# Will this change to a Trainium2 kernel pass its check?

The kernel runs 3 model parts in a row (vith, stable3, phimoe) on the 8 cores of one Trainium2 chip. It is written with Tile and Bass and kept as a source tree under src/, which a build step joins into one file. The check builds it, runs it in the instruction-level simulator with the race detector on, and compares the outputs with a reference. The source before the change passes.

## The change

~~~diff
--- a/src/common/rank0.py
+++ b/src/common/rank0.py
@@ -9,11 +9,11 @@
 class Rank0:
     def __init__(self, env):
         self.env, self.waiting = env, []
-    def publish(self, out, mine, first, tiles):
+    def publish(self, out, mine, first, tiles, col=0):
         env, (rows, width) = self.env, mine.shape
         env.arena.count += 1
         whole = env.nc.dram_tensor(f"rows_{env.arena.count}", [CORES * rows, width], BF16)
-        to = out[128 * first:128 * (first + tiles), :].rearrange("(i r b) d -> r i b d", r=CORES, b=16)
+        to = out[128 * first:128 * (first + tiles), col:col + width].rearrange("(i r b) d -> r i b d", r=CORES, b=16)
         with env.tc.collective(replica_groups=GROUPS, shared_outs=[whole[:, :]], sems=1, stream=f"rank0.{env.arena.count}") as cc:
             for arm in env.tc.SwitchCoreId([POOL], n=ARMS):
                 rank = arm.logical % CORES
--- a/src/phimoe/config.py
+++ b/src/phimoe/config.py
@@ -1,5 +1,9 @@
 TOKENS, DIM, KT = 256, 2048, 16
-EXPERTS, FF, FT, FW = 2, 448, 4, 112
+EXPERTS, FF = 2, 448
+CHUNK, CHUNKS = 64, TOKENS // 64
 EPS = 1e-6
 OWN = 32
+FT = 7
+HALVES = 2
+HALF = DIM // HALVES
 
--- a/src/phimoe/down.py
+++ /dev/null
@@ -1,17 +0,0 @@
-from src.common import mm
-from src.common.exchange import Exchange
-from src.phimoe import config as c
-def open_exchange(env):
-    env.got_moe = env.place("phimoe.got")
-    env.moves["y2"] = Exchange(env, env.got_moe)
-def run(env):
-    part = env.place("phimoe.part")
-    for i in range(2):
-        for n in range(4):
-            cols = slice(n * 512, (n + 1) * 512)
-            ps = env.bank(4 + n, [128, 512], name="down3")
-            mm.group(env, ps[:], [(env.hidT3[:, e * c.FT + f, i * 128:(i + 1) * 128], env.w_down3[e][:, f, cols])
-                                  for e in range(c.EXPERTS) for f in range(c.FT)])
-            mm.copy(env, "act" if n % 2 else "dve", part[:, i, cols], ps[:])
-    env.moves["y2"].scatter(part, "R (S b) i d -> S (R b) i d", b=16)
-
--- /dev/null
+++ b/src/phimoe/expert.py
@@ -0,0 +1,38 @@
+from concourse import mybir
+from src.common import mm, norm, turn
+from src.phimoe import config as c
+ACT = mybir.ActivationFunctionType
+def gather(env, sel, banks):
+    hT = env.place("phimoe.hT")
+    for first in range(0, c.KT, 4):
+        ps = env.bank(banks[first // 4 % len(banks)], [128, 4, 2 * c.CHUNK], name="hT3")
+        for n in range(4):
+            mm.group(env, ps[:, n, :], [(turn.features(env.h_all[:, i, :], c.KT, first + n), sel[:, i, :]) for i in range(2)])
+        for n in range(4):
+            k = first + n
+            norm.gain_bias(env, "act" if n % 2 else "dve", hT[:, k, :], ps[:, n, :], env.consts.column("phimoe_g_m", k), env.consts.column("phimoe_b_m", k))
+    return hT
+def hidden(env, e, hT, bank, copy=0):
+    nc, w = env.nc, env.w_in[e][:].rearrange("p k (j m) -> p k m j", m=c.FT)
+    ps = env.bank(bank, [128, c.FT, c.CHUNK], name="up3")
+    for m in range(c.FT):
+        mm.group(env, ps[:, m, :], [(w[:, k, m, :], hT[:, k, e * c.CHUNK:(e + 1) * c.CHUNK]) for k in range(c.KT)])
+    silu, hid = env.place("phimoe.silu", e), env.place("phimoe.hid", e + c.EXPERTS * copy)
+    for odd in range(2):
+        rows, n = slice(64 * odd, 64 * odd + 64), 4 - odd
+        nc.scalar.activation(silu[rows, 0:n, :], ps[0:64, odd::2, :], ACT.Silu)
+        nc.vector.tensor_mul(hid[rows, 0:n, :], silu[rows, 0:n, :], ps[64:128, odd::2, :])
+    return hid
+def down(env, hids, n, y, bank, engine):
+    cols = slice(n * 512, (n + 1) * 512)
+    ps = env.bank(bank, [2 * c.CHUNK, 512], name="down3")
+    for q in range(4):
+        rows = slice(0, 128 if q < 3 else 64)
+        for e, hid in enumerate(hids):
+            env.nc.tensor.matmul(ps[e * c.CHUNK:(e + 1) * c.CHUNK, :], hid[rows, q, :], env.w_down3[e][rows, q, cols], start=q == 0, stop=q == 3)
+    mm.copy(env, engine, y[:, cols], ps[:])
+def scatter(env, back, y, n, i, bank):
+    ps = env.bank(bank, [128, 512], name="back3")
+    env.nc.tensor.matmul(ps[:], back[:, i, :], y[:, n * 512:(n + 1) * 512], start=True, stop=True)
+    return ps
+
--- a/src/phimoe/hand.py
+++ b/src/phimoe/hand.py
@@ -1,25 +1,14 @@
-from src.common import mm, norm, turn
-from src.common.env import BF16, F32
+from src.common import norm
+from src.common.env import BF16
 from src.common.exchange import Exchange
 from src.phimoe import config as c
 def open_exchange(env):
-    env.hT3_all = env.place("phimoe.hT_all")
-    env.moves["hT3"] = Exchange(env, env.hT3_all)
+    env.h_all = env.place("phimoe.h_all")
+    env.moves["h"] = Exchange(env, env.h_all)
 def run(env):
-    nc, x2 = env.nc, env.y1[0][:, 0:c.DIM]
+    x2 = env.y1[0][:, 0:c.DIM]
     mean, rstd = norm.stats_of(env, [norm.pieces(x2, c.DIM, 512)], c.EPS)
-    hn, hT = env.place("phimoe.hn"), env.place("phimoe.hT")
+    hn = env.place("phimoe.hn")
     norm.normalize(env, hn[:], x2, mean, rstd)
-    pt = env.bank(0, [128, c.KT, c.OWN], BF16, "hT3")
-    for k in range(c.KT):
-        turn.block(env, pt[:, k, :], turn.features(hn, c.KT, k))
-    for k in range(c.KT):
-        norm.gain_bias(env, "act" if k % 2 else "dve", hT[:, k, :], pt[:, k, :], env.consts.column("phimoe_g_m", k), env.consts.column("phimoe_b_m", k))
-    env.moves["hT3"].gather(hT, "R p k j -> S p R k j")
-    env.gate_rows = env.place("phimoe.gate_rows")
-    for e in range(c.EXPERTS):
-        ps = env.bank(1 + e, [128, c.TOKENS], F32, "gate_row")
-        for i in range(2):
-            nc.tensor.matmul(ps[:, i * 128:(i + 1) * 128], env.gates[:, i, e:e + 1].to_broadcast([128, 128]), env.consts.ident[:], start=True, stop=True)
-        mm.copy(env, "act", env.gate_rows[:, e, :], ps[:])
+    env.moves["h"].gather(hn, "R (i b) d -> S (R b) i d", b=16)
 
--- /dev/null
+++ b/src/phimoe/layer.py
@@ -0,0 +1,37 @@
+from src.common import mm
+from src.common.exchange import Exchange
+from src.phimoe import config as c
+from src.phimoe import expert, route, spill
+def prepare(env):
+    route.slots(env, 7)
+    env.sel, env.back = route.select(env, 0, 6, 0)
+def open_exchanges(env):
+    env.got_moe = [env.place("phimoe.got", half) for half in range(c.HALVES)]
+    for half in range(c.HALVES):
+        env.moves["y2", half] = Exchange(env, env.got_moe[half])
+def run(env, filler):
+    over = env.nc.values_load(env.flag[0:1, 0:1], min_val=0, max_val=1)
+    hT = expert.gather(env, env.sel, (0, 1, 2, 3))
+    hids = [expert.hidden(env, e, hT, 4 + e) for e in range(c.EXPERTS)]
+    spill.run(env, over)
+    filler()
+    y = env.place("phimoe.y")
+    for half in range(c.HALVES):
+        part = env.place("phimoe.part", half)
+        for n in (2 * half, 2 * half + 1):
+            expert.down(env, hids, n, y, n % 2, "act")
+            for i in range(2):
+                ps = expert.scatter(env, env.back, y, n, i, 2 + (2 * n + i) % 4)
+                mm.copy(env, "act" if i else "dve", part[:, i, (n % 2) * 512:(n % 2) * 512 + 512], ps[:])
+        spill.add(env, over, part, half)
+        env.moves["y2", half].scatter(part, "R (S b) i d -> S (R b) i d", b=16)
+def reduce(env, half):
+    y2 = env.place("phimoe.y2", half)
+    for n in range(2):
+        ps, at = env.bank(2 * half + n, [c.OWN, 512], name="y2"), half * c.HALF + n * 512
+        env.nc.tensor.matmul(ps[:], env.consts.ident[0:c.OWN, 0:c.OWN], env.y1[0][:, at:at + 512], start=True, stop=False)
+        for i in range(2):
+            env.nc.tensor.matmul(ps[:], env.consts.window(i, c.OWN), env.got_moe[half][:, i, n * 512:(n + 1) * 512], start=False, stop=i == 1)
+        mm.copy(env, "act" if n else "dve", y2[:, n * 512:(n + 1) * 512], ps[:])
+    return y2
+
--- a/src/phimoe/load.py
+++ b/src/phimoe/load.py
@@ -2,19 +2,14 @@
 from src.phimoe import config as c
 from src.vith.load import rows_of
 PACKET = 2048
-def _experts(env, name):
-    ws = [env.place("phimoe." + name, e) for e in range(c.EXPERTS)]
-    return ws, [Load(w, (w[:], rows_of(env.ins["phimoe_" + name][e, :, :])), packet=PACKET) for e, w in enumerate(ws)]
-def gate(env):
-    env.w_gate, loads = _experts(env, "w_gate")
-    return loads
-def up(env):
-    env.w_up3, loads = _experts(env, "w_up")
-    return loads
+def up(env, e):
+    w = env.w_in[e] = env.place(f"phimoe.w_in.{e}")
+    return [Load(w, *((w[:, :, n * c.FF:(n + 1) * c.FF], rows_of(env.ins["phimoe_" + name][e, :, :])) for n, name in enumerate(("w_gate", "w_up"))))]
 def down(env):
     env.w_down3 = [env.place("phimoe.w_down", e) for e in range(c.EXPERTS)]
-    rows = [env.ins["phimoe_w_down"][e, :, :].rearrange("(k p) d -> k p d", p=c.FW) for e in range(c.EXPERTS)]
-    return [Load(w, *((w[:, f, :], rows[e][f, :, :]) for f in range(c.FT)), packet=PACKET) for e, w in enumerate(env.w_down3)]
+    rows = [env.ins["phimoe_w_down"][e, :, :].rearrange("(j m) d -> m j d", m=c.FT) for e in range(c.EXPERTS)]
+    return [Load(w, *((w[64 * (m % 2):64 * (m % 2) + 64, m // 2, :], rows[e][m, :, :]) for m in range(c.FT)), packet=PACKET)
+            for e, w in enumerate(env.w_down3)]
 def gates(env):
     g = env.gates = env.place("phimoe.gates")
     return [Load(g, (g[:], env.ins["phimoe_gates"][:, :].rearrange("(i p) e -> p i e", p=128)))]
--- a/src/phimoe/plan.py
+++ b/src/phimoe/plan.py
@@ -1,20 +1,30 @@
+from concourse import mybir
 from src.common.arena import Buf
 from src.common.env import BF16, F32, P
 from src.phimoe import config as c
+SLOTS = c.EXPERTS * c.CHUNK
 BUFFERS = (
-    Buf("phimoe.w_gate", (P, c.KT, c.FF), BF16, "vith.up.z", "phimoe.up", c.EXPERTS),
-    Buf("phimoe.w_up", (P, c.KT, c.FF), BF16, "stable3.qkv", "phimoe.up", c.EXPERTS),
-    Buf("phimoe.w_down", (c.FW, c.FT, c.DIM), BF16, "stable3.attn", "phimoe.down", c.EXPERTS),
-    Buf("phimoe.gates", (P, 2, c.EXPERTS), BF16, "start", "phimoe.up"),
-    Buf("phimoe.gate_rows", (P, c.EXPERTS, c.TOKENS), BF16, "phimoe.hand", "phimoe.up"),
+    Buf("phimoe.w_in.0", (P, c.KT, 2 * c.FF), BF16, "vith.up.z", "phimoe.up"),
+    Buf("phimoe.w_in.1", (P, c.KT, 2 * c.FF), BF16, "stable3.qkv", "phimoe.up"),
+    Buf("phimoe.w_down", (P, 4, c.DIM), BF16, "stable3.attn", "phimoe.down", c.EXPERTS),
+    Buf("phimoe.gates", (P, 2, c.EXPERTS), BF16, "start", "phimoe.down"),
+    Buf("phimoe.route", (P, 6, 2, c.EXPERTS), F32, "vith.up.z", "phimoe.down"),
+    Buf("phimoe.upper", (P, P), BF16, "start", "vith.down.z"),
+    Buf("phimoe.all_ones", (P, P), BF16, "start", "vith.down.z"),
+    Buf("phimoe.iota", (P, c.CHUNK), F32, "start", "phimoe.down"),
+    Buf("phimoe.sel", (P, 2, SLOTS), BF16, "vith.up.z", "phimoe.down", 2),
+    Buf("phimoe.spread", (P, 2, SLOTS), BF16, "vith.up.z", "phimoe.down"),
+    Buf("phimoe.back", (SLOTS, 2, P), BF16, "vith.up.z", "phimoe.down", 2),
+    Buf("phimoe.flag", (1, 1), mybir.dt.int32, "vith.up.z", "phimoe.down"),
     Buf("phimoe.hn", (c.OWN, c.DIM), BF16, "phimoe.hand", "phimoe.hand"),
-    Buf("phimoe.hT", (P, c.KT, c.OWN), BF16, "phimoe.hand", "phimoe.hand"),
-    Buf("phimoe.hT_all", (P, 8, c.KT, c.OWN), BF16, "stable3.first", "phimoe.up"),
-    Buf("phimoe.silu", (c.FW, c.TOKENS), F32, "phimoe.up", "phimoe.up", 2),
-    Buf("phimoe.hid", (c.FW, c.TOKENS), F32, "phimoe.up", "phimoe.up", 2),
-    Buf("phimoe.hidT", (c.FW, c.EXPERTS * c.FT, c.TOKENS), BF16, "phimoe.up", "phimoe.down"),
-    Buf("phimoe.part", (P, 2, c.DIM), BF16, "phimoe.down", "phimoe.reduce"),
-    Buf("phimoe.got", (P, 2, c.DIM), BF16, "phimoe.hand", "phimoe.reduce"),
-    Buf("phimoe.y2", (c.OWN, c.DIM), BF16, "phimoe.reduce", "phimoe.reduce"),
+    Buf("phimoe.h_all", (P, 2, c.DIM), BF16, "stable3.first", "phimoe.down"),
+    Buf("phimoe.hT", (P, c.KT, SLOTS), BF16, "phimoe.up", "phimoe.down"),
+    Buf("phimoe.silu", (P, 4, c.CHUNK), F32, "phimoe.up", "phimoe.down", c.EXPERTS),
+    Buf("phimoe.hid", (P, 4, c.CHUNK), BF16, "phimoe.up", "phimoe.down", 2 * c.EXPERTS),
+    Buf("phimoe.y", (SLOTS, c.DIM), BF16, "phimoe.down", "phimoe.down"),
+    Buf("phimoe.extra", (P, 2, c.DIM), BF16, "phimoe.up", "phimoe.down"),
+    Buf("phimoe.part", (P, 2, c.HALF), BF16, "phimoe.down", "phimoe.reduce", c.HALVES),
+    Buf("phimoe.got", (P, 2, c.HALF), BF16, "phimoe.hand", "phimoe.reduce", c.HALVES),
+    Buf("phimoe.y2", (c.OWN, c.HALF), BF16, "phimoe.reduce", "phimoe.reduce", c.HALVES),
 )
 
--- a/src/phimoe/reduce.py
+++ /dev/null
@@ -1,12 +0,0 @@
-from src.common import mm
-from src.phimoe import config as c
-def run(env):
-    y2 = env.place("phimoe.y2")
-    for n in range(4):
-        cols, ps = slice(n * 512, (n + 1) * 512), env.bank(n, [c.OWN, 512], name="y2")
-        env.nc.tensor.matmul(ps[:], env.consts.ident[0:c.OWN, 0:c.OWN], env.y1[0][:, cols], start=True, stop=False)
-        for i in range(2):
-            env.nc.tensor.matmul(ps[:], env.consts.window(i, c.OWN), env.got_moe[:, i, cols], start=False, stop=i == 1)
-        mm.copy(env, "act" if n % 2 else "dve", y2[:, cols], ps[:])
-    return y2
-
--- /dev/null
+++ b/src/phimoe/route.py
@@ -0,0 +1,44 @@
+from concourse import mybir
+from src.common import mm, turn
+from src.common.env import BF16, F32
+from src.phimoe import config as c
+OP = mybir.AluOpType
+AX = mybir.AxisListType
+GATE, MASK, POS, SLOT, TOTAL = range(5)
+def constants(env):
+    nc = env.nc
+    env.upper, env.all_ones, env.iota = env.place("phimoe.upper"), env.place("phimoe.all_ones"), env.place("phimoe.iota")
+    nc.gpsimd.memset(env.all_ones[:], 1.0)
+    nc.gpsimd.affine_select(out=env.upper[:], in_=env.all_ones[:], compare_op=OP.is_ge, fill=0.0, base=0, pattern=[[1, 128]], channel_multiplier=-1)
+    nc.gpsimd.iota(env.iota[:], pattern=[[1, c.CHUNK]], base=0, channel_multiplier=0, allow_small_or_imprecise_dtypes=True)
+def slots(env, bank):
+    nc, r = env.nc, env.place("phimoe.route")
+    env.route = r
+    mask = env.small.tile([128, 2, c.EXPERTS], BF16, name="gate_mask")
+    nc.vector.tensor_copy(r[:, GATE], env.gates[:])
+    nc.vector.tensor_scalar(r[:, MASK], r[:, GATE], 0.0, None, OP.not_equal)
+    nc.vector.tensor_copy(mask[:], r[:, MASK])
+    ps = env.bank(bank, [128, 3, c.EXPERTS], F32, "route")
+    for i in range(2):
+        mm.group(env, ps[:, i, :], [(env.upper[:], mask[:, i, :])] + [(env.all_ones[:], mask[:, x, :]) for x in range(i)])
+    mm.group(env, ps[:, 2, :], [(env.all_ones[:], mask[:, i, :]) for i in range(2)])
+    nc.vector.tensor_scalar_add(r[:, SLOT], ps[:, 0:2, :], -1.0)
+    most = env.small.tile([128, 1], F32, name="most")
+    nc.vector.tensor_reduce(most[:], ps[:, 2, :], axis=AX.X, op=OP.max)
+    env.flag = env.place("phimoe.flag")
+    nc.vector.tensor_scalar(env.flag[:], most[0:1, :], float(c.CHUNK), None, OP.is_gt)
+def select(env, chunk, bank, copy):
+    nc, r = env.nc, env.route
+    at = env.small.tile([128, 2, c.EXPERTS], F32, name="chunk_slot")
+    nc.vector.tensor_scalar_add(at[:], r[:, SLOT], float(-c.CHUNK * chunk))
+    sel, spread, back = env.place("phimoe.sel", copy), env.place("phimoe.spread"), env.place("phimoe.back", copy)
+    pt = env.bank(bank, [2 * c.CHUNK, 2, 128], BF16, "back")
+    for i in range(2):
+        for e in range(c.EXPERTS):
+            cols, one = slice(e * c.CHUNK, (e + 1) * c.CHUNK), slice(e, e + 1)
+            nc.vector.tensor_scalar(sel[:, i, cols], env.iota[:], at[:, i, one], r[:, MASK, i, one], OP.is_equal, OP.mult)
+            nc.vector.tensor_scalar_mul(spread[:, i, cols], sel[:, i, cols], r[:, GATE, i, one])
+        turn.block(env, pt[:, i, :], spread[:, i, :])
+    mm.copy(env, "dve", back[:], pt[:])
+    return sel, back
+
--- /dev/null
+++ b/src/phimoe/spill.py
@@ -0,0 +1,22 @@
+from src.phimoe import config as c
+from src.phimoe import expert, route
+def run(env, over):
+    env.extra = env.place("phimoe.extra")
+    with env.tc.If(over > 0, preferred_fallthrough_block=False, name="spill"):
+        for chunk in range(1, c.CHUNKS):
+            sel, back = route.select(env, chunk, 7, 1)
+            hT = expert.gather(env, sel, (2, 3))
+            hids = [expert.hidden(env, e, hT, 4 + e, 1) for e in range(c.EXPERTS)]
+            y = env.place("phimoe.y")
+            for n in range(4):
+                expert.down(env, hids, n, y, 6, "dve")
+                for i in range(2):
+                    ps, out = expert.scatter(env, back, y, n, i, 7), env.extra[:, i, n * 512:(n + 1) * 512]
+                    if chunk == 1:
+                        env.nc.vector.tensor_copy(out, ps[:])
+                    else:
+                        env.nc.vector.tensor_add(out, out, ps[:])
+def add(env, over, part, half):
+    with env.tc.If(over > 0, preferred_fallthrough_block=False, name="spill_add"):
+        env.nc.vector.tensor_add(part[:], part[:], env.extra[:, :, half * c.HALF:(half + 1) * c.HALF])
+
--- a/src/phimoe/up.py
+++ /dev/null
@@ -1,19 +0,0 @@
-from concourse import mybir
-from src.common import mm
-from src.phimoe import config as c
-ACT = mybir.ActivationFunctionType
-def run(env):
-    nc = env.nc
-    env.hidT3 = env.place("phimoe.hidT")
-    for e in range(c.EXPERTS):
-        for f in range(c.FT):
-            n, cols = e * c.FT + f, slice(f * c.FW, (f + 1) * c.FW)
-            ps = env.bank(n % 4, [c.FW, 2, c.TOKENS], name="up3")
-            for m, w in enumerate((env.w_gate[e], env.w_up3[e])):
-                mm.group(env, ps[:, m, :], [(w[:, k, cols], env.hT3_all[:, :, k, :]) for k in range(c.KT)])
-            silu, hid = env.place("phimoe.silu", n % 2), env.place("phimoe.hid", n % 2)
-            nc.scalar.activation(silu[:], ps[:, 0, :], ACT.Silu)
-            nc.vector.tensor_mul(hid[:], silu[:], ps[:, 1, :])
-            nc.vector.tensor_mul(env.hidT3[:, n, :].rearrange("p (i r b) -> p r i b", i=2, r=8), hid[:].rearrange("p (r i b) -> p r i b", r=8, i=2),
-                                 env.gate_rows[0:c.FW, e, :].rearrange("p (i r b) -> p r i b", i=2, r=8))
-
--- a/src/schedule.py
+++ b/src/schedule.py
@@ -5,7 +5,7 @@
 from src.common.consts import Consts
 from src.common.rank0 import Rank0
 from src.common.stream import Stream
-from src.phimoe import down as moe_down, hand as moe_hand, load as moe_load, plan as moe_plan, reduce as moe_reduce, up as moe_up
+from src.phimoe import config as mc, hand as moe_hand, layer as moe, load as moe_load, plan as moe_plan, route
 from src.stable3 import fold, hand as lm_hand, layer, load as lm_load, oproj as lm_oproj, plan as lm_plan, reduce as lm_reduce
 from src.vith import attn, config as c, down, front, ln2, load, oproj, plan, reduce, up
 PE, ACT, DVE, POOL = (getattr(mybir.EngineType, name) for name in ("PE", "Activation", "DVE", "Pool"))
@@ -19,7 +19,7 @@
     env.arena = Arena(sbuf, psum, bufs, SBUF_BYTES)
     print("arena peak", env.arena.peak)
     env.stream, env.rank0, env.moves = Stream(env), Rank0(env), {}
-    env.x1, env.x1_parts, env.h2T_all, env.hidT, env.got, env.y0, env.got_mix, env.got3 = {}, {}, {}, {}, {}, {}, {}, {}
+    env.x1, env.x1_parts, env.h2T_all, env.hidT, env.got, env.y0, env.got_mix, env.got3, env.w_in = {}, {}, {}, {}, {}, {}, {}, {}, {}
     with tc.manual_schedule(engines={PE, ACT, DVE, POOL}):
         begin(env)
         vith(env)
@@ -38,6 +38,7 @@
         attn.open_exchange(env, g)
     k.rest()
     k.make_columns(1)
+    route.constants(env)
     fold.columns(env)
 def vith(env):
     front.run(env)
@@ -56,11 +57,12 @@
     oproj.piece(env, c.R, 1)
     oproj.piece(env, c.R, 2)
     h2 = ln2.normalize(env, c.R)
-    env.stream.start(moe_load.gate(env))
+    env.stream.start(moe_load.up(env, 0))
     up.run(env, c.Z, [lambda: ln2.turned(env, c.R, h2), lambda: ln2.keep(env, c.R)], fold.weight_steps(env))
     lm_hand.open_exchanges(env)
     down.open_exchanges(env, c.R)
     layer.begin(env)
+    moe.prepare(env)
     sums = reduce.Reduce(env, c.Z, (0, 1, 2))
     down.run(env, c.Z, [lambda m=m: sums.begin(m) for m in range(3)])
     up.run(env, c.R)
@@ -69,7 +71,7 @@
     lm_hand.run(env, env.y0[c.Z], 6)
     down.run(env, c.R)
 def stable3(env):
-    env.stream.start(moe_load.up(env))
+    env.stream.start(moe_load.up(env, 1))
     lm_oproj.open_exchanges(env, 0)
     moe_hand.open_exchange(env)
     env.rank0.publish(env.outs[0], env.y0[c.Z], 2, 4)
@@ -80,16 +82,15 @@
     lm_reduce.run(env, env.y0[c.Z], 0, (0, 1, 2, 3))
     layer.second_oproj(env, 0)
     moe_hand.run(env)
-    moe_down.open_exchange(env)
+    moe.open_exchanges(env)
     env.rank0.publish(env.outs[0], env.y0[c.R], 0, 2)
     layer.second_oproj(env, 1)
 def phimoe(env):
-    moe_up.run(env)
     env.rank0.publish(env.outs[1], env.y1[0], 0, 2)
-    lm_reduce.run(env, env.y0[c.Z], 1, (4, 5, 6, 7))
-    moe_down.run(env)
+    moe.run(env, lambda: lm_reduce.run(env, env.y0[c.Z], 1, (4, 5, 6, 7)))
     env.rank0.publish(env.outs[1], env.y1[1], 2, 2)
     env.rank0.store()
-    env.rank0.publish(env.outs[2], moe_reduce.run(env), 0, 2)
+    for half in range(mc.HALVES):
+        env.rank0.publish(env.outs[2], moe.reduce(env, half), 0, 2, half * mc.HALF)
     env.rank0.store()
 
~~~

## Review

The diff's plan.py rewrites the phimoe Buf list with named first and last phases, imported from src.common.arena, and schedule.py constructs Arena there. Question: how does the arena turn the first and last names of a Buf into byte offsets?

~~~text
$ cat -n src/common/arena.py | sed -n '1,75p'
1	import random
2	from dataclasses import dataclass
3	from concourse import mybir
4	from src.common import clock
5	BANK = 2048
6	GRAIN = 64
7	@dataclass(frozen=True)
8	class Buf:
9	    name: str
10	    shape: tuple
11	    dtype: object
12	    first: str
13	    last: str
14	    copies: int = 1
15	    @property
16	    def bytes(self):
17	        n = mybir.dt.size(self.dtype)
18	        for d in self.shape[1:]:
19	            n *= d
20	        return -(-n // GRAIN) * GRAIN
21	    @property
22	    def life(self):
23	        return clock.at(self.first), clock.at(self.last)
24	def _fit(bufs):
25	    placed, offsets = [], {}
26	    for b in bufs:
27	        size, (lo, hi) = b.bytes * b.copies, b.life
28	        assert lo <= hi, f"{b.name}: lives backwards"
29	        at = 0
30	        for o, n in sorted((o, n) for o, n, (s, e) in placed if s <= hi and lo <= e):
31	            if at + size <= o:
32	                break
33	            at = max(at, o + n)
34	        placed.append((at, size, (lo, hi)))
35	        offsets[b.name] = at
36	    return offsets, max(o + n for o, n, _ in placed)
37	def solve(bufs, limit):
38	    rng = random.Random(1)
39	    by_size = sorted(bufs, key=lambda b: (-b.bytes * b.copies, b.name))
40	    best = _fit(by_size)
41	    for _ in range(400):
42	        if best[1] <= limit:
43	            break
44	        best = min(best, _fit(sorted(by_size, key=lambda b: -b.bytes * b.copies * rng.uniform(0.5, 2))), key=lambda f: f[1])
45	    assert best[1] <= limit, f"the buffers need {best[1]} bytes of {limit}"
46	    return best
47	class Arena:
48	    def __init__(self, sbuf, psum, bufs, limit):
49	        self.sbuf, self.psum = sbuf, psum
50	        self.bufs = {b.name: b for b in bufs}
51	        assert len(self.bufs) == len(bufs), "two buffers of one name"
52	        self.offsets, self.peak = solve(bufs, limit)
53	        self.count = 0
54	    def place(self, name, copy=0):
55	        b = self.bufs[name]
56	        assert 0 <= copy < b.copies
57	        self.count += 1
58	        label = f"{name.replace('.', '_')}_{self.count}"
59	        return self.sbuf.tile(list(b.shape), b.dtype, name=label, tag=label, offset=self.offsets[name] + copy * b.bytes)
60	    def bank(self, first, shape, dtype, name="ps"):
61	        self.count += 1
62	        label = f"{name}_{self.count}"
63	        return self.psum.tile(list(shape), dtype, name=label, tag=label, offset=first * BANK)
~~~

Arena.place makes a fresh tile at a fixed offset for each placement, and _fit keeps bytes apart just for Bufs whose clock lives overlap (arena.py lines 29-36, 54-59). Lives come from the imported clock. Question: what is the order of the phase names in src/common/clock.py, on which phimoe.upper, phimoe.all_ones and phimoe.h_all now depend?

~~~text
$ cat -n src/common/clock.py | sed -n '1,30p'
1	STAGES = (
2	    "start",
3	    "vith.qkv", "vith.attn.z", "vith.attn.r",
4	    "vith.oproj.z", "vith.ln2.z", "vith.oproj.r", "vith.ln2.r",
5	    "vith.up.z", "vith.down.z", "vith.up.r", "vith.reduce.z", "stable3.hand", "vith.down.r",
6	    "stable3.qkv", "stable3.first", "stable3.attn", "phimoe.hand",
7	    "phimoe.up", "stable3.reduce", "phimoe.down", "phimoe.reduce",
8	    "end",
9	)
10	def at(stage):
11	    return STAGES.index(stage)
~~~

Arena lives are clock.at(first) to clock.at(last), as arena.py lines 22-23 showed, so they hold only if the emission order agrees. The diff's schedule.py hunks place route.constants, moe.prepare and moe.run. Question: in what order does src/schedule.py emit the phases around those hunks?

~~~text
$ cat -n src/schedule.py | sed -n '1,80p'
1	import concourse.bass as bass
2	from concourse import mybir
3	from src.common import attend, consts
4	from src.common.arena import Arena
5	from src.common.consts import Consts
6	from src.common.rank0 import Rank0
7	from src.common.stream import Stream
8	from src.phimoe import down as moe_down, hand as moe_hand, load as moe_load, plan as moe_plan, reduce as moe_reduce, up as moe_up
9	from src.stable3 import fold, hand as lm_hand, layer, load as lm_load, oproj as lm_oproj, plan as lm_plan, reduce as lm_reduce
10	from src.vith import attn, config as c, down, front, ln2, load, oproj, plan, reduce, up
11	PE, ACT, DVE, POOL = (getattr(mybir.EngineType, name) for name in ("PE", "Activation", "DVE", "Pool"))
12	SBUF_BYTES = 205 * 1024
13	def run(env, stack):
14	    tc, nc = env.tc, env.nc
15	    bufs = consts.BUFFERS + plan.BUFFERS + lm_plan.BUFFERS + moe_plan.BUFFERS
16	    sbuf = stack.enter_context(tc.tile_pool(name="arena", bufs=1))
17	    psum = stack.enter_context(tc.tile_pool(name="banks", bufs=1, space=bass.MemoryType.PSUM))
18	    env.small = stack.enter_context(tc.tile_pool(name="small", bufs=4))
19	    env.arena = Arena(sbuf, psum, bufs, SBUF_BYTES)
20	    print("arena peak", env.arena.peak)
21	    env.stream, env.rank0, env.moves = Stream(env), Rank0(env), {}
22	    env.x1, env.x1_parts, env.h2T_all, env.hidT, env.got, env.y0, env.got_mix, env.got3 = {}, {}, {}, {}, {}, {}, {}, {}
23	    with tc.manual_schedule(engines={PE, ACT, DVE, POOL}):
24	        begin(env)
25	        vith(env)
26	        stable3(env)
27	        phimoe(env)
28	def begin(env):
29	    env.consts = k = Consts(env)
30	    env.stream.start([k.columns_load(0)] + load.first(env) + [k.columns_load(1)] + lm_load.qkv(env) + load.rest(env) + lm_load.rest(env)
31	                     + moe_load.gates(env))
32	    load.own_rows(env)
33	    env.qkT = env.place("vith.qkT")
34	    attend.pad(env, env.qkT, 2)
35	    k.make_columns(0)
36	    front.begin(env)
37	    for g in c.GROUPS:
38	        attn.open_exchange(env, g)
39	    k.rest()
40	    k.make_columns(1)
41	    fold.columns(env)
42	def vith(env):
43	    front.run(env)
44	    for g in c.GROUPS:
45	        ln2.open_exchanges(env, g)
46	    attn.run(env, fold.Bias(env, (attend.MIX, *attend.WEIGHTS)).steps())
47	    for g in c.GROUPS:
48	        oproj.begin(env, g)
49	    for n in range(3):
50	        oproj.piece(env, c.Z, n)
51	    down.open_exchanges(env, c.Z)
52	    h2 = ln2.normalize(env, c.Z)
53	    oproj.piece(env, c.R, 0)
54	    ln2.turned(env, c.Z, h2)
55	    ln2.keep(env, c.Z)
56	    oproj.piece(env, c.R, 1)
57	    oproj.piece(env, c.R, 2)
58	    h2 = ln2.normalize(env, c.R)
59	    env.stream.start(moe_load.gate(env))
60	    up.run(env, c.Z, [lambda: ln2.turned(env, c.R, h2), lambda: ln2.keep(env, c.R)], fold.weight_steps(env))
61	    lm_hand.open_exchanges(env)
62	    down.open_exchanges(env, c.R)
63	    layer.begin(env)
64	    sums = reduce.Reduce(env, c.Z, (0, 1, 2))
65	    down.run(env, c.Z, [lambda m=m: sums.begin(m) for m in range(3)])
66	    up.run(env, c.R)
67	    for m in range(3):
68	        sums.finish(m)
69	    lm_hand.run(env, env.y0[c.Z], 6)
70	    down.run(env, c.R)
71	def stable3(env):
72	    env.stream.start(moe_load.up(env))
73	    lm_oproj.open_exchanges(env, 0)
74	    moe_hand.open_exchange(env)
75	    env.rank0.publish(env.outs[0], env.y0[c.Z], 2, 4)
76	    layer.first_half(env, reduce.Reduce(env, c.R, (6, 7, 6)).all)
77	    env.stream.start(moe_load.down(env))
78	    lm_oproj.open_exchanges(env, 1)
79	    layer.second_half(env)
80	    lm_reduce.run(env, env.y0[c.Z], 0, (0, 1, 2, 3))
~~~

The clock puts phimoe.up before stable3.reduce and phimoe.down (clock.py lines 6-7); schedule.py line 71 opens stable3. Hazard A: the diff places phimoe.y inside spill.run, before filler, yet its life starts at phimoe.down. Others: flag's If, w_in's early load, banks 6-7 in moe.prepare, exchanges of h and y2. Question: which stable3 Bufs live up to phimoe.up or stable3.reduce?

~~~text
$ cat -n src/stable3/plan.py | sed -n '1,70p'
1	from src.common.arena import Buf
2	from src.common.env import BF16, F32, P
3	from src.stable3 import config as c
4	BUFFERS = (
5	    Buf("stable3.w_lo", (P, 3, c.KT, c.WIDTH), BF16, "start", "stable3.first"),
6	    Buf("stable3.w_hi", (P, 3, c.KT, c.WIDTH), BF16, "start", "vith.down.z"),
7	    Buf("stable3.b_cols", (P, 2 * c.KT, 32), BF16, "start", "vith.qkv"),
8	    Buf("stable3.bias", (P, 3 * c.WIDTH), BF16, "start", "stable3.first"),
9	    Buf("stable3.w_o", (P, 3, c.DIM), BF16, "start", "phimoe.hand"),
10	    Buf("stable3.trig", (P, 2, c.TILES, c.ROPE), BF16, "start", "stable3.first"),
11	    Buf("stable3.zn", (c.OWN, c.HALF), BF16, "stable3.hand", "stable3.hand"),
12	    Buf("stable3.zT", (P, c.KT // 2, c.OWN), BF16, "stable3.hand", "stable3.hand", 2),
13	    Buf("stable3.zT_all", (P, 8, c.KT // 2, c.OWN), BF16, "vith.up.z", "stable3.qkv", 2),
14	    Buf("stable3.hT", (P, c.KT, P), BF16, "stable3.hand", "stable3.first", c.TILES),
15	    Buf("stable3.qk", (P, 2 * c.HEADS, c.HD), BF16, "stable3.qkv", "stable3.first", 4),
16	    Buf("stable3.turned", (P, 4, 2 * c.HEADS, c.ROPE), BF16, "stable3.qkv", "stable3.first", 2),
17	    Buf("stable3.v", (P, c.TILES, c.HEADS, c.HD + 1), BF16, "vith.down.z", "stable3.attn"),
18	    Buf("stable3.qkT", (P, 2 * c.HEADS, c.TOKENS), BF16, "vith.down.z", "stable3.attn"),
19	    Buf("stable3.pT", (P, c.HEADS, c.PT[-1]), BF16, "stable3.first", "stable3.attn"),
20	    Buf("stable3.mix", (P, c.WIDTH), BF16, "stable3.first", "stable3.attn", 2),
21	    Buf("stable3.mixT", (P, 3, c.TOKENS), BF16, "vith.down.z", "phimoe.hand"),
22	    Buf("stable3.part.0", (P, 2, c.DIM // 2), BF16, "stable3.first", "phimoe.hand", 2),
23	    Buf("stable3.got.0", (P, 2, c.DIM // 2), BF16, "vith.up.r", "phimoe.hand", 2),
24	    Buf("stable3.part.1", (P, 2, c.DIM // 2), BF16, "stable3.attn", "stable3.reduce", 2),
25	    Buf("stable3.got.1", (P, 2, c.DIM // 2), BF16, "stable3.attn", "stable3.reduce", 2),
26	    Buf("stable3.y1.0", (32, c.DIM), BF16, "phimoe.hand", "phimoe.reduce"),
27	    Buf("stable3.y1.1", (32, c.DIM), BF16, "stable3.reduce", "phimoe.reduce"),
28	)
~~~

The emission order read so far ends at schedule.py line 80, and the placing of phimoe.y ahead of its life is the open hazard. To work out offsets each Buf of the four lists at schedule.py line 15 is needed. Question: what shapes, types, lives and copies do the Bufs in src/ have, vith and consts included?

~~~text
$ grep -rnE 'Buf\("(vith|const|col|ident|win|common|stable3\.(y|got))|^    Buf\("[a-oq-z]|_BYTES = |BUFFERS = ' src
src/stable3/plan.py:4:BUFFERS = (
src/stable3/plan.py:5:    Buf("stable3.w_lo", (P, 3, c.KT, c.WIDTH), BF16, "start", "stable3.first"),
src/stable3/plan.py:6:    Buf("stable3.w_hi", (P, 3, c.KT, c.WIDTH), BF16, "start", "vith.down.z"),
src/stable3/plan.py:7:    Buf("stable3.b_cols", (P, 2 * c.KT, 32), BF16, "start", "vith.qkv"),
src/stable3/plan.py:8:    Buf("stable3.bias", (P, 3 * c.WIDTH), BF16, "start", "stable3.first"),
src/stable3/plan.py:9:    Buf("stable3.w_o", (P, 3, c.DIM), BF16, "start", "phimoe.hand"),
src/stable3/plan.py:10:    Buf("stable3.trig", (P, 2, c.TILES, c.ROPE), BF16, "start", "stable3.first"),
src/stable3/plan.py:11:    Buf("stable3.zn", (c.OWN, c.HALF), BF16, "stable3.hand", "stable3.hand"),
src/stable3/plan.py:12:    Buf("stable3.zT", (P, c.KT // 2, c.OWN), BF16, "stable3.hand", "stable3.hand", 2),
src/stable3/plan.py:13:    Buf("stable3.zT_all", (P, 8, c.KT // 2, c.OWN), BF16, "vith.up.z", "stable3.qkv", 2),
src/stable3/plan.py:14:    Buf("stable3.hT", (P, c.KT, P), BF16, "stable3.hand", "stable3.first", c.TILES),
src/stable3/plan.py:15:    Buf("stable3.qk", (P, 2 * c.HEADS, c.HD), BF16, "stable3.qkv", "stable3.first", 4),
src/stable3/plan.py:16:    Buf("stable3.turned", (P, 4, 2 * c.HEADS, c.ROPE), BF16, "stable3.qkv", "stable3.first", 2),
src/stable3/plan.py:17:    Buf("stable3.v", (P, c.TILES, c.HEADS, c.HD + 1), BF16, "vith.down.z", "stable3.attn"),
src/stable3/plan.py:18:    Buf("stable3.qkT", (P, 2 * c.HEADS, c.TOKENS), BF16, "vith.down.z", "stable3.attn"),
src/stable3/plan.py:19:    Buf("stable3.pT", (P, c.HEADS, c.PT[-1]), BF16, "stable3.first", "stable3.attn"),
src/stable3/plan.py:20:    Buf("stable3.mix", (P, c.WIDTH), BF16, "stable3.first", "stable3.attn", 2),
src/stable3/plan.py:21:    Buf("stable3.mixT", (P, 3, c.TOKENS), BF16, "vith.down.z", "phimoe.hand"),
src/stable3/plan.py:22:    Buf("stable3.part.0", (P, 2, c.DIM // 2), BF16, "stable3.first", "phimoe.hand", 2),
src/stable3/plan.py:23:    Buf("stable3.got.0", (P, 2, c.DIM // 2), BF16, "vith.up.r", "phimoe.hand", 2),
src/stable3/plan.py:24:    Buf("stable3.part.1", (P, 2, c.DIM // 2), BF16, "stable3.attn", "stable3.reduce", 2),
src/stable3/plan.py:25:    Buf("stable3.got.1", (P, 2, c.DIM // 2), BF16, "stable3.attn", "stable3.reduce", 2),
src/stable3/plan.py:26:    Buf("stable3.y1.0", (32, c.DIM), BF16, "phimoe.hand", "phimoe.reduce"),
src/stable3/plan.py:27:    Buf("stable3.y1.1", (32, c.DIM), BF16, "stable3.reduce", "phimoe.reduce"),
src/schedule.py:12:SBUF_BYTES = 205 * 1024
src/common/consts.py:13:BUFFERS = (
src/common/consts.py:14:    Buf("ident", (P, P), BF16, "start", "end"),
src/common/consts.py:15:    Buf("neg_ident", (P, P), BF16, "start", "stable3.attn"),
src/common/consts.py:16:    Buf("ones", (1, P), BF16, "start", "end"),
src/common/consts.py:17:    Buf("neg_half", (P, 1), F32, "start", "end"),
src/common/consts.py:18:    Buf("sel", (P, 2 * SEL + 16), BF16, "start", "end"),
src/common/consts.py:19:    Buf("mask_tr", (P, P), BF16, "start", "stable3.attn"),
src/common/consts.py:20:    Buf("mask_rt", (P, P), BF16, "start", "stable3.attn"),
src/common/consts.py:21:    Buf("raw", (P, WIDTH), BF16, "start", "vith.attn.z", 2),
src/common/consts.py:22:    Buf("columns", (P, WIDTH), F32, "start", "end"),
src/common/consts.py:23:    Buf("strips", (P, P), BF16, "start", "stable3.first"),
src/vith/plan.py:5:    Buf("vith.x", (P, c.DIM), BF16, "start", "vith.qkv", 6),
src/vith/plan.py:6:    Buf("vith.xn", (P, c.DIM), BF16, "vith.qkv", "vith.qkv", 4),
src/vith/plan.py:7:    Buf("vith.hT", (P, c.KT, c.TOKENS), BF16, "vith.qkv", "vith.qkv"),
src/vith/plan.py:8:    Buf("vith.w_qkv", (P, 3, c.KT, 160), BF16, "start", "vith.qkv"),
(53 lines in all)
~~~

In stable3/plan.py, part.1 and got.1 live to stable3.reduce, so besides w_in, which ends at phimoe.up, these are Bufs that phimoe.y, starting at phimoe.down, may share bytes with; the consts list showed too, and the listing stopped inside src/vith/plan.py. Question: which vith Bufs are there, and do any reach the late phases?

~~~text
$ cat -n src/vith/plan.py | sed -n '1,50p'
1	from src.common.arena import Buf
2	from src.common.env import BF16, P
3	from src.vith import config as c
4	ONCE = (
5	    Buf("vith.x", (P, c.DIM), BF16, "start", "vith.qkv", 6),
6	    Buf("vith.xn", (P, c.DIM), BF16, "vith.qkv", "vith.qkv", 4),
7	    Buf("vith.hT", (P, c.KT, c.TOKENS), BF16, "vith.qkv", "vith.qkv"),
8	    Buf("vith.w_qkv", (P, 3, c.KT, 160), BF16, "start", "vith.qkv"),
9	    Buf("vith.b_qkv", (1, c.QKV), BF16, "start", "vith.qkv"),
10	    Buf("vith.qk", (P, 320), BF16, "vith.qkv", "vith.qkv", 3),
11	    Buf("vith.v", (P, c.TILES, c.HEADS, c.HD + 1), BF16, "vith.qkv", "vith.attn.r"),
12	    Buf("vith.qkT", (P, 4, c.TOKENS), BF16, "start", "vith.attn.r"),
13	    Buf("vith.mix", (P, 160), BF16, "vith.attn.z", "vith.attn.r", 3),
14	    Buf("vith.w_oA", (P, 8, c.DIM), BF16, "start", "vith.oproj.r"),
15	    Buf("vith.w_oB", (P, 2, c.DIM), BF16, "start", "vith.oproj.r"),
16	    Buf("vith.b_o", (1, c.DIM), BF16, "start", "vith.oproj.r"),
17	    Buf("vith.b_down", (1, c.DIM), BF16, "start", "stable3.first"),
18	    Buf("vith.w_up", (P, c.KT, c.FF), BF16, "start", "vith.up.r"),
19	    Buf("vith.w_down", (P, c.FT, c.DIM), BF16, "start", "vith.down.r"),
20	)
21	def _group(g):
22	    def at(stage):
23	        return "stable3.first" if (stage, g) == ("reduce", c.R) else f"vith.{stage}.{g.name}"
24	    last = "stable3.reduce" if g is c.Z else at("reduce")
25	    return (
26	        Buf(g.buf("pT"), (P, c.HEADS, c.TILES, g.tokens), BF16, "vith.attn.z", at("attn")),
27	        Buf(g.buf("mixA"), (P, 8, g.own), BF16, at("attn"), at("oproj")),
28	        Buf(g.buf("mixB"), (32, 8, g.own), BF16, at("attn"), at("oproj")),
29	        Buf(g.buf("gotA"), (P, 8, g.own), BF16, "start", at("oproj")),
30	        Buf(g.buf("gotB"), (P, 2, g.own), BF16, "start", at("oproj")),
31	        Buf(g.buf("x_own"), (g.own, c.DIM), BF16, "start", at("oproj")),
32	        Buf(g.buf("x1_hi"), (g.own, c.DIM), BF16, at("oproj"), at("reduce")),
33	        Buf(g.buf("x1_lo"), (g.own, c.DIM), BF16, at("oproj"), at("reduce")),
34	        Buf(g.buf("h2"), (g.own, c.DIM), BF16, at("ln2"), at("ln2")),
35	        Buf(g.buf("h2T"), (P, c.KT // 2, g.own), BF16, at("ln2"), at("ln2"), 2),
36	        Buf(g.buf("h2T_all"), (P, 8, c.KT // 2, g.own), BF16, "vith.attn.z", at("up"), 2),
37	        Buf(g.buf("hidT"), (P, c.FT, g.tokens), BF16, at("up"), at("down")),
38	        Buf(g.buf("part"), (P, g.tiles, 512), BF16, at("down"), at("reduce"), 3),
39	        Buf(g.buf("got"), (P, g.tiles, 512), BF16, "vith.ln2.z", at("reduce"), 3),
40	        Buf(g.buf("y0"), (g.own, c.DIM), BF16, "vith.ln2.r", last),
41	    )
42	BUFFERS = ONCE + _group(c.Z) + _group(c.R)
~~~

The Bufs of stable3/plan.py use c.DIM, c.KT, c.WIDTH, c.TILES and others, and those of consts.py use WIDTH and SEL, none of them yet printed. Question: which numbers do the config modules and consts.py give for these names, so that the offsets of _fit can be computed for phimoe.y?

~~~text
$ grep -rnE '^(TOKENS|DIM|KT|[A-Z][A-Z0-9_, ]*) = .*[0-9A-Z]$|^(PT|R|Z|GROUPS|WIDTH|SEL|BF16)\b.*=' src
src/stable3/config.py:1:TOKENS, DIM, HALF = 512, 2560, 1280
src/stable3/config.py:2:TILES, KT = 4, HALF // 128
src/stable3/config.py:3:HEADS, HD, ROPE = 4, 80, 10
src/stable3/config.py:4:WIDTH = HEADS * HD
src/stable3/config.py:5:EPS, SCALE = 1e-6, 0.111803399
src/stable3/config.py:6:OWN = 64
src/stable3/config.py:8:PT = (0, 512, 896, 1152, 1280)
src/stable3/hand.py:6:N = c.KT // 2
src/stable3/attn.py:4:PAIR = 2
src/stable3/fold.py:7:STRIP = 32
src/schedule.py:12:SBUF_BYTES = 205 * 1024
src/common/rank0.py:5:POOL, SP = mybir.EngineType.Pool, mybir.EngineType.SP
src/common/rank0.py:6:ARMS = 128
src/common/arena.py:5:BANK = 2048
src/common/arena.py:6:GRAIN = 64
src/common/consts.py:6:MASKED = -1.0e30
src/common/consts.py:11:WIDTH = sum(n for _, n in COLUMNS)
src/common/consts.py:12:SEL, EARLY = 48, 2
src/common/env.py:3:BF16 = mybir.dt.bfloat16
src/common/env.py:4:F32 = mybir.dt.float32
src/common/env.py:5:P = 128
src/common/env.py:6:CORES = 8
src/common/exchange.py:3:GROUPS = [list(range(CORES))]
src/common/attend.py:7:ROW = 96
src/common/attend.py:8:SCORES, WEIGHTS, ROWS, MIX = (0, 2), (4, 5), 6, 7
src/vith/config.py:2:TOKENS, DIM = 768, 1280
src/vith/config.py:3:TILES, KT = TOKENS // 128, DIM // 128
src/vith/config.py:4:HEADS, HD = 2, 80
src/vith/config.py:5:QKV = 3 * HEADS * HD
src/vith/config.py:6:FF, FT = 640, 5
src/vith/config.py:7:EPS, SCALE = 1e-6, 0.111803399
src/vith/config.py:24:Z, R = Group("z", 2, 4), Group("r", 0, 2)
src/vith/config.py:25:GROUPS = (Z, R)
src/phimoe/config.py:1:TOKENS, DIM, KT = 256, 2048, 16
src/phimoe/config.py:2:EXPERTS, FF, FT, FW = 2, 448, 4, 112
src/phimoe/config.py:3:EPS = 1e-6
src/phimoe/config.py:4:OWN = 32
src/phimoe/load.py:4:PACKET = 2048
~~~

The configs give w_in 28672 bytes each and y 4096. With Bufs by size, w_down 0-32768, w_in.0 32768-61440, part 32768-40960, y1.1 40960-46080, y falls at 46080-50176, inside w_in.0; the limit may force another order. Question: what does Tile do on placing a tile over bytes whose older tile is read later?

~~~text
$ grep -rnE '(releas|overlap|evict|deadlock|stale).*(tile|offset|slot)|(tile|offset|slot).*(releas|overlap|evict|deadlock|stale)' docs
(library or docs, not printed)
~~~

The search named docs/trainium-docs/programming-models/02-tile.md line 48: tiles placed by hand may overlap, and Tile adds waits at a tile's first write; the rest of the rule was cut off. Question: do lines 44-90 there say whether that wait covers reads emitted later of the older tile, and what then becomes of the build or the read?

~~~text
$ cat -n docs/trainium-docs/programming-models/02-tile.md | sed -n '44,92p'
(library or docs, not printed)
~~~

Line 63 of the Tile page answers: a tile written before an If, used inside it, with another tile on its bytes written inside, is a build deadlock; w_in and y fit that if their bytes meet. Next hazards: banks 6-7 in moe.prepare, and got.1 or y0.z under y. Question: which banks and tiles do the stable3 functions around moe.prepare and filler take?

~~~text
$ grep -rnE '^def |\.bank\(|env\.y0|env\.got3' src/stable3
src/stable3/reduce.py:4:def run(env, z, half, banks):
src/stable3/reduce.py:9:            ps = env.bank(banks[(3 * side + n) % len(banks)], [32, width], name="y1")
src/stable3/reduce.py:12:                env.nc.tensor.matmul(ps[:], env.consts.window(i, 32), env.got3[half][side][:, i, at:at + width], start=False, stop=i == 1)
src/stable3/hand.py:7:def open_exchanges(env):
src/stable3/hand.py:11:def run(env, z, bank):
src/stable3/hand.py:15:    pt = env.bank(bank, [128, c.KT, c.OWN], BF16, "zT")
src/stable3/hand.py:22:def begin_spread(env):
src/stable3/hand.py:24:def spread(env, i, x, engine):
src/stable3/layer.py:5:def begin(env):
src/stable3/layer.py:13:def first_half(env, filler):
src/stable3/layer.py:57:def second_half(env):
src/stable3/layer.py:73:def second_oproj(env, side):
src/stable3/attn.py:17:        ps = env.bank(attend.SCORES[n], [128, PAIR, 512], name="s_tr3")
src/stable3/attn.py:24:        ps = self.env.bank(bank, [128, PAIR, 256], name="max_row3")
src/stable3/attn.py:35:        ps = env.bank(attend.WEIGHTS[j % 2], [128, PAIR, 256], name="s_rt3")
src/stable3/attn.py:50:        ps = env.bank(bank, [128, c.HEADS, c.HD + 1], name="mix3")
src/stable3/attn.py:57:        pt = env.bank(bank, [128, 3, 128], BF16, "mixT3")
src/stable3/attn.py:62:def units(env, half):
src/stable3/rope.py:2:def run(env, qk, i):
src/stable3/fold.py:8:def columns(env):
src/stable3/fold.py:22:            self.ps = env.bank(self.banks[n], [128, c.WIDTH], F32, "bias3")
src/stable3/fold.py:29:def weight_steps(env):
src/stable3/fold.py:31:def _weight(env, k):
src/stable3/load.py:4:def qkv(env):
src/stable3/load.py:11:def rest(env):
src/stable3/qkv.py:12:            ps[n] = env.bank(self.banks[n], [128, c.WIDTH], name="qkv3")
src/stable3/qkv.py:24:        pt = env.bank(bank, [c.HD, 2 * c.HEADS, 128], BF16, "qkT3")
src/stable3/oproj.py:5:def open_exchanges(env, half):
src/stable3/oproj.py:6:    env.got3[half] = [env.place(f"stable3.got.{half}", side) for side in range(2)]
src/stable3/oproj.py:8:        env.moves["o3", half, side] = Exchange(env, env.got3[half][side])
src/stable3/oproj.py:9:def run(env, half, banks, side):
src/stable3/oproj.py:15:            ps = env.bank(banks[(2 * n + i) % len(banks)], [128, width], name="o3")
~~~

The diff gives reduce, down, up and the ln2 steps around moe.prepare unchanged, and schedule.py lines 63-70 showed sums on banks 0, 1, 2 opened after it. The bank hazard needs both sides. Question: which banks do the src/vith files take around moe.prepare's banks 6 and 7, and does a tile of theirs span that point?

~~~text
$ grep -rnE '^def |^    def |\.bank\(' src/vith
src/vith/down.py:5:def open_exchanges(env, g):
src/vith/down.py:9:def run(env, g, between=()):
src/vith/down.py:13:            ps = env.bank(BANKS[(g.tiles * m + n) % 3], [128, width], name="down")
src/vith/reduce.py:4:    def __init__(self, env, g, banks):
src/vith/reduce.py:7:    def begin(self, m):
src/vith/reduce.py:9:        ps, cols = env.bank(self.banks[m], [g.own, width], name="y0"), slice(at, at + width)
src/vith/reduce.py:14:    def finish(self, m):
src/vith/reduce.py:19:    def all(self):
src/vith/config.py:14:    def own(self):
src/vith/config.py:17:    def tokens(self):
src/vith/config.py:20:    def cols(self):
src/vith/config.py:22:    def buf(self, name):
src/vith/config.py:26:def cuts(width=DIM, step=512):
src/vith/ln2.py:5:def normalize(env, g):
src/vith/ln2.py:13:def open_exchanges(env, g):
src/vith/ln2.py:17:def turned(env, g, h2):
src/vith/ln2.py:19:    pt = env.bank(6 if g is c.Z else 7, [128, c.KT, g.own], BF16, "h2T")
src/vith/ln2.py:28:def keep(env, g):
src/vith/front.py:6:    def __init__(self, env, g):
src/vith/front.py:8:    def stats(self):
src/vith/front.py:11:    def normalize(self, engine="act"):
src/vith/front.py:21:    def turn(self):
src/vith/front.py:25:            ps = env.bank(TURN[first // 4], [128, len(ks), 256], BF16, "hT")
src/vith/front.py:32:def products(env, i):
src/vith/front.py:33:    nc, ps = env.nc, env.bank(QKV[i % 2], [128, c.QKV], name="qkv")
src/vith/front.py:41:def heads(env, i, qk):
src/vith/front.py:42:    pt = env.bank(HEADS[i % 2], [c.HD, 4, 128], BF16, "qkT")
src/vith/front.py:46:def begin(env):
src/vith/front.py:52:def run(env):
src/vith/attn.py:6:    def __init__(self, env, g, heads):
src/vith/attn.py:9:    def fronts(self):
src/vith/attn.py:12:    def backs(self):
src/vith/attn.py:16:    def _front(self, x, n):
src/vith/attn.py:18:        ps = env.bank(attend.SCORES[n % 2], [128, 2, 512], name="s_tr")
src/vith/attn.py:22:    def rows(self):
src/vith/attn.py:24:        ps = env.bank(attend.ROWS, [128, len(self.heads), g.tokens], name="max_row")
src/vith/attn.py:30:    def _back(self, j):
src/vith/attn.py:32:        ps = env.bank(attend.WEIGHTS[j % 2], [128, n, self.g.tokens], name="s_rt")
src/vith/attn.py:37:    def __init__(self, env, g):
src/vith/attn.py:40:    def values(self, n):
(60 lines in all)
~~~

Banks found: ln2.turned takes 6 for z and 7 for r (ln2.py line 19), called at schedule.py lines 54 and 60, both before moe.prepare; reduce banks open at Reduce.begin, so no printed vith tile spans it. stable3/reduce.py line 12 reads got.1. Question: does lm_reduce, run as filler after the If, read the passed y0 too, so that y on either's bytes would also wait on later work?

~~~text
$ cat -n src/stable3/reduce.py | sed -n '1,20p'
1	from src.common import mm
2	from src.stable3 import config as c
3	from src.stable3.oproj import CUTS
4	def run(env, z, half, banks):
5	    y1 = env.y1[half] = env.place(f"stable3.y1.{half}")
6	    pick = env.consts.ident[0:c.OWN, 32 * half:32 * half + 32]
7	    for side in range(2):
8	        for n, (at, width) in enumerate(CUTS):
9	            ps = env.bank(banks[(3 * side + n) % len(banks)], [32, width], name="y1")
10	            env.nc.tensor.matmul(ps[:], pick, z[:, at:at + width], start=True, stop=False)
11	            for i in range(2):
12	                env.nc.tensor.matmul(ps[:], env.consts.window(i, 32), env.got3[half][side][:, i, at:at + width], start=False, stop=i == 1)
13	            mm.copy(env, "act" if n % 2 else "dve", y1[:, side * c.HALF + at:side * c.HALF + at + width], ps[:])
~~~

The filler reads z (y0) and got.1 at reduce.py lines 10 and 12, so both outlive the If, while w_in is read again inside it in each later chunk. The life of phimoe.y, phimoe.down alone, overlaps none of them. The exact offset stays unproved, since the first order of _fit likely exceeds the limit and seeded tries follow. Question: does the build accept phimoe.y inside the If?

## Verdict

1. The change routes tokens to 64-slot chunks; spill.run handles chunks 1-3 inside tc.If. It runs before filler (stable3.reduce), in stage phimoe.up.
2. The arena separates Bufs just where clock lives meet (arena.py 30). phimoe.y lives in phimoe.down alone, yet spill.run places and writes it two stages earlier. w_in.0 and w_in.1 end at phimoe.up; got.1 and y0.z end at stable3.reduce. Nothing keeps y off their bytes.
3. By size order: w_down 0-32768, w_in.0 32768-61440, part 32768-40960, y1.1 40960-46080, y 46080-50176, inside w_in.0. That order likely exceeds 209920, so a seeded order decides; y, small and fitted lowest-first, likely still lands on w_in. Open, but weighted heavily.
4. w_in is loaded before the If and read by hidden inside it; y is written inside. If their bytes meet, the Tile page (02-tile.md 63) calls this a compile deadlock. On got.1 or y0 the write would likely wait for filler's later reads (reduce.py 10, 12). Whether the flag is set at run time does not matter to the build.
5. Other phimoe Bufs used in the If (h_all, w_down, hT, silu, hid, sel, spread, back, route, iota, extra) live through phimoe.down: closed by the diff's plan. Banks 6-7 in prepare: ln2.turned comes earlier, but layer.begin was not read: open, light. The exchanges, w_in's early load and the flag's control were not read: open, light.

Forecast: deadlock.

## The check

~~~text
tile_stack_vith_stable3_phimoe.py: 42 modules, 1400 lines
E   concourse.bass_interp.DeadlockException: Deadlock detected!
E   Tile phimoe_y_364_3323 (needed by I-3333, InstTensorCopy from src/common/mm.py:10) is waiting for a slot of tag 'phimoe_y_364' (without tag= or offset=, a tile's tag is its name) of pool 'arena' (bufs=1); live tiles on the bytes of that tag's free slots: phimoe_w_in_1_220_1532.
E   If tiles on the same bytes must be live at the same time, give one of them other bytes, for example with offset= or a larger ring window.
Core 0 deadlocked waiting for tile slot phimoe_y_364_3323 (space=SB, bytes=524288, tag=Some("phimoe_y_364_arena_95")) in I-3333
(cores stuck: [0]; every core's waits and its program are in check.log)
1 failed
~~~

## Finding the cause

The build refuses phimoe.y, placed on the live bytes of phimoe.w_in.1, as Hazard A held; the seeded layout put y on w_in.1 where the hand sum had w_in.0. The diff's plan.py line for phimoe.y is the cure's place. Question: with the life of y starting at phimoe.up, does the arena fit and the check pass?

The message names phimoe_y_364, needed by a copy at src/common/mm.py:10, waiting for bytes on which phimoe_w_in_1_220 is live. In plan.py the change gives phimoe.y the life phimoe.down to phimoe.down and w_in.1 a life ending at phimoe.up, so _fit (arena.py lines 30-33) may lay both on the same bytes. But spill.run also places y, and expert.down writes it, inside the If that comes before filler, in phimoe.up. There w_in.1 was loaded before the If and hidden reads it inside, in chunks 1, 2 and 3. By line 63 of the Tile page w_in.1 then holds its bytes to the end of the If, yet the write of y inside the If needs them. The line that set it off is the Buf line of phimoe.y in src/phimoe/plan.py.

~~~diff
--- a/src/phimoe/plan.py
+++ b/src/phimoe/plan.py
@@ -21,7 +21,7 @@
     Buf("phimoe.hT", (P, c.KT, SLOTS), BF16, "phimoe.up", "phimoe.down"),
     Buf("phimoe.silu", (P, 4, c.CHUNK), F32, "phimoe.up", "phimoe.down", c.EXPERTS),
     Buf("phimoe.hid", (P, 4, c.CHUNK), BF16, "phimoe.up", "phimoe.down", 2 * c.EXPERTS),
-    Buf("phimoe.y", (SLOTS, c.DIM), BF16, "phimoe.down", "phimoe.down"),
+    Buf("phimoe.y", (SLOTS, c.DIM), BF16, "phimoe.up", "phimoe.down"),
     Buf("phimoe.extra", (P, 2, c.DIM), BF16, "phimoe.up", "phimoe.down"),
     Buf("phimoe.part", (P, 2, c.HALF), BF16, "phimoe.down", "phimoe.reduce", c.HALVES),
     Buf("phimoe.got", (P, 2, c.HALF), BF16, "phimoe.hand", "phimoe.reduce", c.HALVES),
~~~

With y alive from phimoe.up, _fit keeps it off w_in.0, w_in.1, got.1, part.1 and y0.z, so the wait for the slot should go away and the build likely completes. The 4096 bytes more in phimoe.up likely fit under the limit, and the outputs likely match the reference.

~~~text
tile_stack_vith_stable3_phimoe.py: 42 modules, 1400 lines
Relative error of output 0 in the simulator: 3.463e-03
Relative error of output 1 in the simulator: 5.075e-03
Relative error of output 2 in the simulator: 6.137e-03
1 passed
~~~

## Why

In src/phimoe/plan.py the change lets phimoe.y live in phimoe.down alone and ends phimoe.w_in.1 at phimoe.up, so _fit may give both the same bytes. Yet spill.run writes y inside its If, and hidden reads w_in.1 there, loaded before that If. For tiles placed with offset=, 02-tile.md has the compile deadlock when an If uses a tile written before it and writes a second tile sharing those bytes. The build stopped with phimoe_y_364 waiting for bytes on which phimoe_w_in_1_220 was live; starting y's life at phimoe.up made the check pass. The runs do not separate the If's hold on w_in.1 from its reads in later chunks. What failed was a tile written inside an If before its declared life, on bytes of a tile this If reads; what held was a life covering that write.

Read before the verdict: src/common/arena.py:1-75, src/common/clock.py:1-30, src/schedule.py:1-80, src/stable3/plan.py:1-70, src/vith/plan.py:1-50, docs/trainium-docs/programming-models/02-tile.md:44-92, src/stable3/reduce.py:1-20.
